# Will this change to a Trainium2 kernel pass its check?

The kernel runs 4 model parts in a row (deberta, vae, musicgen, opt350) on the 8 cores of one Trainium2 chip. It is written with Tile and Bass and kept as a source tree under src/, which a build step joins into one file. The check builds it, runs it in the instruction-level simulator with the race detector on, and compares the outputs with a reference. The source before the change passes.

## The change

~~~diff
--- a/src/deberta/ffn.py
+++ b/src/deberta/ffn.py
@@ -75,7 +75,7 @@
             ready.append(residual(k, s, m, bank, "b_down", d.x1, d))
         s.pe.last(*d.w_down, *d.hid)
         squared = square(k, s, d.work, d.sq, PARTS, centre(k, s, d.z, d.zb, d.work, 6, ready, PARTS))
-        dve.after(*deviation(k, s, d.sq, d.stat[:], 7, PARTS, squared, lambda: keep_warm(k, 5, 11)))
+        dve.after(*deviation(k, s, d.sq, d.stat[:], 7, PARTS, squared, lambda: keep_warm(k, 5, 20)))
         c, y = own(d.work[:]), own(d.y0T[:])
         spread = own(d.stat[:].unsqueeze(1)).to_broadcast([128, 2, *c.shape[2:]])
         rooted = [dve.up(nc.vector.tensor_tensor(c[:, b:b + 2], c[:, b:b + 2], spread, ALU.mult)) for b in (0, 2)]
--- a/src/musicgen/attention.py
+++ b/src/musicgen/attention.py
@@ -73,7 +73,7 @@
         s.act.last(m.hT, m.small, k.mp.cols, k.consts.eps, k.arena.psum, m.kT, m.s, m.p, m.soft)
 def to_memory(k, m):
     with k.sections.open("m_cross") as s:
-        keep_warm(k, 7, 12)
+        keep_warm(k, 7, 4)
         ready = normed(k, s, m, "c", project_out(k, s, m.got[0], m.w["o"], 12))
         kept = list(project(k, s, m, ready, ((4, "cq", m.qT, False),)))
         attend(k, s, m, m.ckT, m.cv, m.mix[1], False, kept)
--- a/src/musicgen/memory.py
+++ b/src/musicgen/memory.py
@@ -3,12 +3,12 @@
 def keys_and_values(k, m):
     nc = k.nc
     with k.sections.open("m_memory") as s:
-        ps = k.arena.bank_bf(1)[:, 0:MB * T].rearrange("p (a t) -> p a t", t=T)
+        ps = k.arena.bank_bf(4)[:, 0:MB * T].rearrange("p (a t) -> p a t", t=T)
         for a in range(MB):
             mm = nc.tensor.transpose(ps[:, a, :], m.mem[:, 128 * a:128 * a + 128], k.consts.eye[:])
         s.dve.after(s.pe, s.pe.up(mm))
         s.pe.after(s.dve, s.dve.up(nc.vector.tensor_copy(m.memT[:], ps)))
-        out = k.arena.bank(2)
+        out = k.arena.bank(5)
         accumulate(nc, out[:, 0:T], [(m.w["ck"][:, a, :], m.memT[:, a, :]) for a in range(MB)])
         s.dve.after(s.pe, s.pe.up(accumulate(nc, out[:, 128:256], [(m.memT[:, a, :], m.w["cv"][:, a, :]) for a in range(MB)])))
         s.dve.up(nc.vector.tensor_copy(m.ckT[:], out[:, 0:T]))
--- a/src/schedule.py
+++ b/src/schedule.py
@@ -21,7 +21,7 @@
 from src.opt350 import layer as opt350
 from src.opt350.config import VECTORS as OPT_VECTORS
 from src.opt350.plan import Plan as OptPlan
-from src.vae import conv, edges
+from src.vae import conv, edges, fuse
 from src.vae import layer as vae
 from src.vae import output as vae_output
 from src.vae.config import VECTORS as VAE_VECTORS
@@ -52,19 +52,26 @@
         for p in (k.vp, k.mp, k.op):
             p.turn(7)
         turn_back.finish(k, d)
+        fuse.first(k, e)
         k.stream.hold(e.norms[0].got[:])
         musicgen.load(k, m, "o")
     def second():
+        fuse.second(k, e)
+        turn_back.turn(k, d)
         k.stream.hold(e.norms[1].got[:])
-        opt350.load(k, o, "k_past", "v_past")
+        opt350.load(k, o, "k_past")
     def third():
         k.stream.hold(e.got_x[:])
-        musicgen.load(k, m, "co", "up", "down")
+        musicgen.load(k, m, "co")
+        opt350.load(k, o, "v_past")
+        musicgen.load(k, m, "up")
     return first, second, third
 def beside_musicgen(k, d, m, o, only):
     def first():
+        memory.keys_and_values(k, m)
         opt_attention.turn_keys(k, o, 0)
         k.stream.hold(m.got[0][:])
+        musicgen.load(k, m, "down")
         opt350.load(k, o, "up")
     def second():
         opt_attention.turn_keys(k, o, 1)
@@ -98,8 +105,6 @@
         vae.run(k, e, d.y0T, beside_vae(k, d, e, m, o))
         opt_attention.clear(k, o)
         only = dict(cond=nc.sync.partition_id() == 0)
-        turn_back.turn(k, d)
-        memory.keys_and_values(k, m)
         opt_attention.turn_keys(k, o, 2)
         k.stream.hold(e.rows[:])
         opt350.load(k, o, "q", "k", "v", "o")
--- a/src/vae/layer.py
+++ b/src/vae/layer.py
@@ -16,12 +16,10 @@
         x.gather_each(4, lambda r: got[0][:, r, :], v.norms[0].pay[:])
         tables.load(k, tables.SILU)
         beside[0]()
-        fuse.first(k, v)
         conv.prepare(k, v)
         conv.first(k, v, y0T)
         x.gather(0, got[1][:], v.norms[1].pay[:])
         beside[1]()
-        fuse.second(k, v)
         conv.second(k, v, y0T)
         x.gather(1, got[2][:, :, 0:STATS], v.norms[2].pay[:, 0:STATS])
         x.gather(2, v.got_x[:].rearrange("p r b t -> p r (b t)"), v.x1b[:].rearrange("p b t -> p (b t)"))
~~~

## Review

The diff moves calls in src/schedule.py between hooks and the main sequence, so the first question is which order the old schedule gives around its hunks: what stands before and after memory.keys_and_values, turn_back.turn and the loads of musicgen and opt350?

~~~text
$ cat -n src/schedule.py | sed -n '40,119p'
40	        self.parity_g = self.rank_g % 2
41	def params(k, stream, layer, prefix, names, slot):
42	    vectors = [(n, k.ins[prefix + n] if n != "time" else k.ins[prefix + n][0, :]) for n in names]
43	    return Params(k, layer, vectors, PARAMS + 512 * slot, stream)
44	def small_loads(k):
45	    k.consts.load_rest(k.stream)
46	    k.vp = params(k, k.stream, "v", "vae_", VAE_VECTORS, 1)
47	    k.mp = params(k, k.stream, "m", "musicgen_", MUSICGEN_VECTORS, 2)
48	    k.op = params(k, k.stream, "o", "opt350_", OPT_VECTORS, 3)
49	def beside_vae(k, d, e, m, o):
50	    def first():
51	        k.consts.cast()
52	        for p in (k.vp, k.mp, k.op):
53	            p.turn(7)
54	        turn_back.finish(k, d)
55	        k.stream.hold(e.norms[0].got[:])
56	        musicgen.load(k, m, "o")
57	    def second():
58	        k.stream.hold(e.norms[1].got[:])
59	        opt350.load(k, o, "k_past", "v_past")
60	    def third():
61	        k.stream.hold(e.got_x[:])
62	        musicgen.load(k, m, "co", "up", "down")
63	    return first, second, third
64	def beside_musicgen(k, d, m, o, only):
65	    def first():
66	        opt_attention.turn_keys(k, o, 0)
67	        k.stream.hold(m.got[0][:])
68	        opt350.load(k, o, "up")
69	    def second():
70	        opt_attention.turn_keys(k, o, 1)
71	        k.stream.hold(m.got[1][:])
72	        deberta.store_output(k, d, only)
73	    def third():
74	        k.stream.hold(m.got_tail[:])
75	        opt350.load(k, o, "down")
76	    return first, second, third
77	def last_stores(k, m, e, only):
78	    vae_output.store_output(k, e, only)
79	    musicgen_output.store(k, m)
80	def run(tc, ins, outs):
81	    with ExitStack() as stack:
82	        stack.enter_context(tc.manual_schedule())
83	        k = Kernel(tc, ins, outs, stack)
84	        nc = k.nc
85	        d, e, m, o = DebertaPlan(k.arena), VaePlan(k.arena), MusicgenPlan(k.arena), OptPlan(k.arena)
86	        k.read_index()
87	        k.consts.load_eye(k.start)
88	        deberta_load.first(k, d)
89	        keep_warm(k, 4, 7, k.consts.ones)
90	        tables.load(k, tables.LN_EXP)
91	        k.dp = params(k, k.side, "d", "deberta_", DEBERTA_VECTORS, 0)
92	        deberta.project_and_mix(k, d, lambda: small_loads(k))
93	        vae.load(k, e, "c1", "c2", *"kvqo")
94	        k.dp.turn(7)
95	        edges.load(k, e)
96	        heads = lambda: musicgen.load(k, m, "mem", "ck", "cv", "q", "k", "v", "cq")
97	        deberta.feed_forward(k, d, heads, conv.tokens, e.norms[0].pay)
98	        vae.run(k, e, d.y0T, beside_vae(k, d, e, m, o))
99	        opt_attention.clear(k, o)
100	        only = dict(cond=nc.sync.partition_id() == 0)
101	        turn_back.turn(k, d)
102	        memory.keys_and_values(k, m)
103	        opt_attention.turn_keys(k, o, 2)
104	        k.stream.hold(e.rows[:])
105	        opt350.load(k, o, "q", "k", "v", "o")
106	        homes = [deberta.home(d), vae_output.home(e)]
107	        musicgen.run(k, m, e.rows, o.xT, homes, beside_musicgen(k, d, m, o, only))
108	        ride = m.y2[:], m.y2_mine[:], "R p c -> S (R p) c"
109	        opt350.run(k, o, lambda: musicgen_output.fold_rows(k, m), ride, lambda: last_stores(k, m, e, only))
~~~

Lines 98-107 of src/schedule.py show that memory.keys_and_values stood before musicgen.run, after vae.run; the change puts it first inside beside_musicgen's first hook. Which banks does keys_and_values in src/musicgen/memory.py write?

~~~text
$ cat -n src/musicgen/memory.py | sed -n '1,30p'
1	from src.common.gemm import accumulate
2	from src.musicgen.config import MB, T
3	def keys_and_values(k, m):
4	    nc = k.nc
5	    with k.sections.open("m_memory") as s:
6	        ps = k.arena.bank_bf(1)[:, 0:MB * T].rearrange("p (a t) -> p a t", t=T)
7	        for a in range(MB):
8	            mm = nc.tensor.transpose(ps[:, a, :], m.mem[:, 128 * a:128 * a + 128], k.consts.eye[:])
9	        s.dve.after(s.pe, s.pe.up(mm))
10	        s.pe.after(s.dve, s.dve.up(nc.vector.tensor_copy(m.memT[:], ps)))
11	        out = k.arena.bank(2)
12	        accumulate(nc, out[:, 0:T], [(m.w["ck"][:, a, :], m.memT[:, a, :]) for a in range(MB)])
13	        s.dve.after(s.pe, s.pe.up(accumulate(nc, out[:, 128:256], [(m.memT[:, a, :], m.w["cv"][:, a, :]) for a in range(MB)])))
14	        s.dve.up(nc.vector.tensor_copy(m.ckT[:], out[:, 0:T]))
15	        s.dve.up(nc.vector.tensor_copy(m.cv[:], out[:, 128:256]))
16	        s.pe.last(m.mem, m.memT, m.w["ck"], m.w["cv"], k.consts.eye, k.arena.psum)
17	        s.dve.last(m.memT, m.ckT, m.cv, k.arena.psum)
~~~

The hook of lines 64-76 in src/schedule.py is handed to musicgen.run at line 107. In src/musicgen/layer.py, where is the first hook called relative to the other sections, and what stands ahead of and behind it?

~~~text
$ cat -n src/musicgen/layer.py | sed -n '1,60p'
1	from src.common.exchange import Exchange
2	from src.musicgen import attention, mlp, output
3	def load(k, m, *names):
4	    for n in names:
5	        if n == "mem":
6	            k.stream.load(m.mem, (m.mem[:], k.ins["musicgen_mem"][:, :]))
7	        else:
8	            k.stream.rows(m.w[n], k.ins["musicgen_w_" + n][:, :])
9	def run(k, m, source, xT, homes, beside):
10	    with Exchange(k, [m.got[0][:], m.got[1][:], m.got_tail[:], m.got_rows[:], *(h[0] for h in homes)], 4 + len(homes)) as x:
11	        attention.to_itself(k, m, source)
12	        x.gather(0, m.got[0][:], m.mix[0][:], hold=True)
13	        x.collect(4, homes[:1])
14	        beside[0]()
15	        attention.to_memory(k, m)
16	        x.gather(1, m.got[1][:], m.mix[1][:], hold=True)
17	        x.collect(5, homes[1:])
18	        beside[1]()
19	        mlp.expand(k, m)
20	        x.gather(2, m.got_tail[:], m.tail[:].rearrange("p a t -> p (a t)"), hold=True)
21	        beside[2]()
22	        mlp.contract(k, m)
23	        x.scatter(3, m.got_rows[:], m.part[:], "R (S p) c -> S (R p) c", p=16)
24	    output.take_tail(k, m, xT)
~~~

Line 14 of src/musicgen/layer.py calls the hook after attention.to_itself and before attention.to_memory, whose section m_cross opens with the changed keep_warm. Lines 6 and 11 of src/musicgen/memory.py use banks 1 and 2, after the change 4 and 5; the lines show s.pe.last and s.dve.last over the psum arena. Which banks do the sections of src/musicgen/attention.py use, and where are ckT and cv read?

~~~text
$ cat -n src/musicgen/attention.py | sed -n '1,80p'
1	from concourse import mybir
2	from src.common import rows
3	from src.common.softmax import soften
4	from src.common.warm import keep_warm
5	from src.musicgen.config import KB, SCALE, T
6	ALU, ACT = mybir.AluOpType, mybir.ActivationFunctionType
7	def project(k, s, m, ready, jobs):
8	    nc = k.nc
9	    for a in range(KB):
10	        s.pe.after(*ready[a])
11	        for bank, w, out, rowwise in jobs:
12	            lhsT, rhs = (m.hT[:, a, :], m.w[w][:, a, :]) if rowwise else (m.w[w][:, a, :], m.hT[:, a, :])
13	            mm = nc.tensor.matmul(k.arena.bank(bank)[:, 0:T], lhsT, rhs, start=a == 0, stop=a == KB - 1)
14	            if a == KB - 1:
15	                s.pe.up(mm)
16	    for i, (bank, w, out, rowwise) in enumerate(jobs):
17	        e = s.dve if i % 2 == 0 else s.act
18	        e.after(s.pe, s.pe.n - len(jobs) + 1 + i)
19	        copy = nc.vector.tensor_copy if i % 2 == 0 else nc.scalar.copy
20	        yield e, e.up(copy(out[:], k.arena.bank(bank)[:, 0:T]))
21	def attend(k, s, m, kT, v, mix, masked, kept):
22	    nc, bank = k.nc, k.arena.bank
23	    pe, dve = s.pe, s.dve
24	    heads = [slice(64 * h, 64 * h + 64) for h in range(2)]
25	    for step in kept[:2]:
26	        pe.after(*step)
27	    scores = [bank(2 + h)[:, 0:T] for h in range(2)]
28	    at = [pe.up(nc.tensor.matmul(scores[h], m.qT[rows_, :], kT[rows_, :], start=True, stop=True)) for h, rows_ in enumerate(heads)]
29	    keep_warm(k, 7, 9)
30	    finished = soften(k, s, scores, m.p, m.soft, SCALE, at, (k.consts.causal32, m.s) if masked else None)
31	    ps = k.arena.bank_bf(6)[:, 0:2 * T].rearrange("p (h t) -> p h t", h=2)
32	    for step in kept[2:]:
33	        pe.after(*step)
34	    for h in range(2):
35	        pe.after(dve, finished[h])
36	        mm = nc.tensor.transpose(ps[:, h, :], m.p[:, h, :], k.consts.eye[:])
37	    dve.after(pe, pe.up(mm))
38	    pe.after(dve, dve.up(nc.vector.tensor_copy(m.pT[:], ps)))
39	    for h, rows_ in enumerate(heads):
40	        mm = nc.tensor.matmul(bank(7)[rows_, 0:T], v[:, rows_], m.pT[:, h, :], start=True, stop=True)
41	    dve.after(pe, pe.up(mm))
42	    dve.up(nc.vector.tensor_copy(mix[:], bank(7)[:, 0:T]))
43	def project_out(k, s, got, w, warm):
44	    steps = []
45	    for n in range(2):
46	        for r in range(8):
47	            mm = k.nc.tensor.matmul(k.arena.bank(n), got[:, r, :], w[:, r, 512 * n:512 * n + 512], start=False, stop=r == 7, skip_group_check=True)
48	        steps.append((s.pe, s.pe.up(mm)))
49	    keep_warm(k, 7, warm)
50	    return steps
51	def normed(k, s, m, which, ready, then=None, between=None):
52	    banks = [k.arena.bank(n) for n in range(2)]
53	    parts = [(x, m.xn[:, 512 * n:512 * n + 512]) for n, x in enumerate(banks)]
54	    return turned(k, s, m, which, rows.normalize(k, s, list(zip(banks, ready)), parts, m.small, then, between))
55	def turned(k, s, m, which, parts, same=False):
56	    return rows.turn(k, s, m.xn, m.hT, k.mp.span("g_" + which, KB), k.mp.span("b_" + which, KB), parts, (2, 3), same)
57	def finish(k, s, m, pe, dve, act):
58	    s.pe.last(m.xn, m.hT, k.consts.eye, k.arena.psum, *pe)
59	    s.dve.last(m.xn, m.hT, m.small, k.mp.cols, k.arena.psum, *dve)
60	    s.act.last(m.xn, m.hT, m.small, k.mp.cols, k.consts.eps, k.arena.psum, *act)
61	def to_itself(k, m, source):
62	    nc = k.nc
63	    with k.sections.open("m_self") as s:
64	        for n in range(2):
65	            nc.tensor.matmul(k.arena.bank(n), k.consts.eye[:], source[:], start=True, stop=True)
66	        keep_warm(k, 7, 6)
67	        parts = rows.normalize(k, s, [(source[:], None)], [(source[:], m.xn[:, 0:512])], m.small)
68	        ready = turned(k, s, m, "a", parts, same=True)
69	        kept = list(project(k, s, m, ready, ((4, "q", m.qT, False), (5, "k", m.kT, False), (6, "v", m.v, True))))
70	        attend(k, s, m, m.kT, m.v, m.mix[0], True, kept)
71	        s.pe.last(source, m.xn, m.hT, k.consts.eye, k.arena.psum, m.w["q"], m.w["k"], m.w["v"], m.qT, m.kT, m.v, m.p, m.pT)
72	        s.dve.last(source, m.xn, m.hT, m.small, k.mp.cols, k.arena.psum, m.qT, m.v, m.s, m.p, m.pT, m.soft, m.mix[0], k.consts.all32)
73	        s.act.last(m.hT, m.small, k.mp.cols, k.consts.eps, k.arena.psum, m.kT, m.s, m.p, m.soft)
74	def to_memory(k, m):
75	    with k.sections.open("m_cross") as s:
76	        keep_warm(k, 7, 12)
77	        ready = normed(k, s, m, "c", project_out(k, s, m.got[0], m.w["o"], 12))
78	        kept = list(project(k, s, m, ready, ((4, "cq", m.qT, False),)))
79	        attend(k, s, m, m.ckT, m.cv, m.mix[1], False, kept)
80	        finish(k, s, m, (m.w["o"], m.w["cq"], m.got[0], m.qT, m.ckT, m.cv, m.p, m.pT),
~~~

Lines 65 and 47 of src/musicgen/attention.py show banks 0 and 1 opened by the residual and added to with start=False, so banks 0 and 1 stay live across the hook; m_self copies banks 4 and 5 out at lines 16-20, awaited at lines 25-26. Open hazards: the address sharing of mem, memT, ckT, cv, ck, the down and v_past tiles, and turn_back.turn, which now runs earlier, in the second vae hook. Where are the arena placements in src/musicgen/plan.py?

~~~text
$ grep -rnE 'arena\.(tile|at|place|alloc|sbuf|view|[a-z_]+)\(|^class |^def .*(turn_keys|clear|keep_warm)' src/musicgen/plan.py
4:class Plan:
~~~

That pattern showed only line 4 of src/musicgen/plan.py, class Plan, and no placement. The placements of src/musicgen/plan.py must be in the body of its class Plan. At which offsets does src/musicgen/plan.py place its tiles?

~~~text
$ grep -rnE '[ =(](place|tile|take|put|at|region|arena|a|t)\(|[0-9]{5,6}|KB_|PARAMS' src/musicgen/plan.py
7:        self.w = {n: at(f"m_w_{n}", [128, KB, 128], BF, o + 2_048 * i) for i, n in enumerate(("q", "k", "v", "cq"))}
9:        self.w |= {n: at(f"m_w_{n}", [128, MB, 128], BF, o + 1_536 * i) for i, n in enumerate(("ck", "cv"))}
11:        self.w |= {n: at(f"m_w_{n}", [128, KB, DIM], BF, o + 16_384 * i) for i, n in enumerate(("o", "co"))}
13:        self.w["up"] = at("m_w_up", [128, KB, HID], BF, o)
14:        self.mem = at("m_mem", [128, MEM], BF, o + 8_192)
15:        self.memT = at("m_memT", [128, MB, T], BF, o + 9_728)
16:        self.ckT = at("m_ckT", [128, T], BF, o + 11_264)
17:        self.cv = at("m_cv", [128, 128], BF, o + 11_520)
18:        self.w["down"] = at("m_w_down", [128, HB, DIM], BF, MUSICGEN_DOWN)
20:        self.x = at("m_x", [T, DIM], F32, o)
21:        self.xn = at("m_xn", [T, DIM], BF, o + 4_096)
22:        self.hT = at("m_hT", [128, KB, T], BF, o + 6_144)
24:        self.qT = at("m_qT", [128, T], BF, o)
25:        self.kT = at("m_kT", [128, T], BF, o + 256)
26:        self.v = at("m_v", [128, 128], BF, o + 512)
27:        self.s = at("m_s", [T, 2, T], F32, o + 768)
28:        self.p = at("m_p", [T, 2, T], BF, o + 1_792)
29:        self.pT = at("m_pT", [T, 2, T], BF, o + 2_304)
32:        self.small = at("m_small", [128, 24], F32, o + 7_424)
33:        self.soft = at("m_soft", [128, 4, 2], F32, o + 7_520)
35:        self.hid = at("m_hid", [128, HB, T], BF, o)
36:        self.part = at("m_part", [T, DIM], BF, o + 1_024)
37:        self.tail = at("m_tail", [128, KB, TAIL], BF, o + 3_072)
38:        self.got_tail = at("m_got_tail", [128, 8, KB * TAIL], BF, o + 3_456)
40:        self.got_rows = at("m_got_rows", [128, DIM], BF, o)
41:        self.y2_mine = at("m_y2_mine", [16, DIM], BF, MUSICGEN_WORK + 6_144)
42:        self.y2 = at("m_y2", [128, DIM], BF, MUSICGEN_WORK + 4_096)
~~~

Lines 7-42 of src/musicgen/plan.py give most offsets relative to o; ckT lies at o + 11264 and mem at o + 8192, while only names of bases such as MUSICGEN_DOWN and MUSICGEN_WORK appear. Which numeric bases do these and the neighbours have over all of src/, so that the late readers of mem, ck, cv can be laid against what is loaded meanwhile?

~~~text
$ grep -rnE '^ +o = |^[A-Z0-9_]*(MUSICGEN|OPT|VAE|DEBERTA|ARENA|PARAMS|WORK|WEIGHTS|KEYS|PAST|BASE)[A-Z0-9_, ]* = ' src
src/opt350/plan.py:14:        o = OPT_WORK
src/deberta/plan.py:9:        o = DEBERTA_TOKENS
src/deberta/plan.py:45:        o = DEBERTA_TOKENS
src/musicgen/plan.py:19:        o = MUSICGEN_WORK
src/vae/plan.py:25:        o = VAE_WORK
src/common/map.py:1:PARAMS = 5_376
src/common/map.py:3:VAE_WEIGHTS = 7_936
src/common/map.py:4:MUSICGEN_WORK = VAE_WEIGHTS
src/common/map.py:5:OPT_WORK = 33_408
src/common/map.py:6:DEBERTA_UP = VAE_WEIGHTS + 40_960
src/common/map.py:7:OPT_WEIGHTS = DEBERTA_UP
src/common/map.py:8:MUSICGEN_DOWN = OPT_WEIGHTS + 16_384
src/common/map.py:9:DEBERTA_DOWN = DEBERTA_UP + 36_864
src/common/map.py:10:VAE_WORK = DEBERTA_DOWN
src/common/map.py:11:DEBERTA_TOKENS = DEBERTA_DOWN + 36_864
src/common/map.py:12:OPT_DOWN = DEBERTA_TOKENS
src/common/map.py:13:OPT_TURNED = DEBERTA_TOKENS + 8_192
src/common/map.py:15:DEBERTA_HEADS = DEBERTA_TOKENS + 30_720
src/common/map.py:16:MUSICGEN_WEIGHTS = DEBERTA_HEADS
~~~

The bases in src/common/map.py give OPT_WEIGHTS = 7936 + 40960 = 48896 and MUSICGEN_DOWN = 48896 + 16384 = 65280; the relative o of ck, cv and mem is still unprinted. Where does o advance in the plans, and at which offsets do the opt350 tiles lie, among them those that line 105 of src/schedule.py loads before the moved readers?

~~~text
$ grep -rnE '\bo \+= |, o = |at\(f?"o(pt)?_' src
src/opt350/plan.py:6:        at, o = arena.place, OPT_WEIGHTS
src/opt350/plan.py:7:        self.w = {n: at(f"o_w_{n}", [128, KB, 128], BF, o + 2_048 * i) for i, n in enumerate("qkv")}
src/opt350/plan.py:8:        self.w["o"] = at("o_w_o", [128, DIM], BF, o + 6_144)
src/opt350/plan.py:9:        self.w["up"] = at("o_w_up", [128, KB, HID], BF, o + 8_192)
src/opt350/plan.py:10:        self.w["down"] = at("o_w_down", [128, HB, DIM], BF, OPT_DOWN)
src/opt350/plan.py:11:        self.k_past = at("o_k_past", [128, B // 2, 2, 128], BF, o + 24_576)
src/opt350/plan.py:12:        self.v_past = at("o_v_past", [128, B // 2, 2, 128], BF, o + 30_720)
src/opt350/plan.py:13:        self.kT = at("o_kT", [128, B // 2, 2, 128], BF, OPT_TURNED)
src/opt350/plan.py:15:        self.xT = at("o_xT", [128, KB, B], BF, o)
src/opt350/plan.py:16:        self.q = at("o_q", [128, B], F32, o + 384)
src/opt350/plan.py:17:        self.k = at("o_k", [128, B], F32, o + 480)
src/opt350/plan.py:18:        self.v = at("o_v", [128, B], F32, o + 576)
src/opt350/plan.py:19:        self.q_two = at("o_q_two", [128, B, 2], F32, o + 672)
src/opt350/plan.py:20:        self.qk = at("o_qk", [128, B, 2], F32, o + 864)
src/opt350/plan.py:21:        self.q_diag = at("o_q_diag", [128, B, 2 * B], BF, o + 1_056)
src/opt350/plan.py:22:        o += 3_360
src/opt350/plan.py:23:        self.p = at("o_p", [2 * B, PAST + 1], F32, o)
src/opt350/plan.py:24:        self.p16 = at("o_p16", [2 * B, PAST], BF, o + 544)
src/opt350/plan.py:25:        self.pT = at("o_pT", [128, 2, 2 * B], BF, o + 1_216 + 6_912)
src/opt350/plan.py:26:        self.new = at("o_new", [2 * B, B], F32, o + 896)
src/opt350/plan.py:27:        self.small = at("o_small", [128, 4], F32, o + 992)
src/opt350/plan.py:28:        self.ones = at("o_ones", [128, 1], F32, o + 1_024)
src/opt350/plan.py:29:        self.vnew = at("o_vnew", [128, B], F32, o + 1_056)
src/opt350/plan.py:30:        self.mix = at("o_mix", [128, B], BF, o + 1_152)
src/opt350/plan.py:31:        self.part = [at(f"o_part{i}", [128, KB, B], BF, o + 1_216 + 384 * i) for i in range(2)]
src/opt350/plan.py:32:        self.got = [at(f"o_got{i}", [128, 8, KB * B], BF, o + 1_984 + 3_072 * i) for i in range(2)]
src/opt350/plan.py:33:        o += 8_320
src/opt350/plan.py:34:        self.z = at("o_z", [128, KB, B], F32, o)
src/opt350/plan.py:35:        self.work = at("o_work", [128, KB, B], F32, o + 768)
src/opt350/plan.py:36:        self.x1 = at("o_x1", [128, KB, B], F32, o + 1_536)
src/opt350/plan.py:37:        self.sq = at("o_sq", [128, KB, B], BF, o + 2_304)
src/opt350/plan.py:38:        self.zb = at("o_zb", [128, KB, B], BF, OPT_WORK + 2_400)
src/opt350/plan.py:39:        self.x1b = at("o_x1b", [128, KB, B], BF, o + 2_688)
src/opt350/plan.py:40:        self.stat = at("o_stat", [128, B], F32, o + 3_072)
src/opt350/plan.py:41:        self.hid = at("o_hid", [128, HB, B], BF, o + 3_264)
src/opt350/plan.py:42:        self.y = at("o_y", [B, DIM], BF, OPT_WORK)
src/deberta/plan.py:18:        o += 30_720
src/deberta/plan.py:20:        o += 6_912
src/deberta/plan.py:22:        o += 5_120
src/deberta/plan.py:26:        o += 8_320
(60 lines in all)
~~~

Lines 6-12 of src/opt350/plan.py place q, k, v, o at 48896 to 57088, up from 57088, v_past from 79616; no o assignment of src/musicgen/plan.py is among the 40 printed lines, so the bases of ck and mem stay open. In src/musicgen/plan.py, on which bases do ck, cv, mem, ckT, co and up stand?

~~~text
$ cat -n src/musicgen/plan.py | sed -n '1,43p'
1	from src.common.arena import BF, F32
2	from src.common.map import MUSICGEN_DOWN, MUSICGEN_WEIGHTS, MUSICGEN_WORK
3	from src.musicgen.config import DIM, HB, HID, KB, MB, MEM, T, TAIL
4	class Plan:
5	    def __init__(self, arena):
6	        at, o = arena.place, MUSICGEN_WEIGHTS
7	        self.w = {n: at(f"m_w_{n}", [128, KB, 128], BF, o + 2_048 * i) for i, n in enumerate(("q", "k", "v", "cq"))}
8	        o += 8_192
9	        self.w |= {n: at(f"m_w_{n}", [128, MB, 128], BF, o + 1_536 * i) for i, n in enumerate(("ck", "cv"))}
10	        o += 3_072
11	        self.w |= {n: at(f"m_w_{n}", [128, KB, DIM], BF, o + 16_384 * i) for i, n in enumerate(("o", "co"))}
12	        o += 32_768
13	        self.w["up"] = at("m_w_up", [128, KB, HID], BF, o)
14	        self.mem = at("m_mem", [128, MEM], BF, o + 8_192)
15	        self.memT = at("m_memT", [128, MB, T], BF, o + 9_728)
16	        self.ckT = at("m_ckT", [128, T], BF, o + 11_264)
17	        self.cv = at("m_cv", [128, 128], BF, o + 11_520)
18	        self.w["down"] = at("m_w_down", [128, HB, DIM], BF, MUSICGEN_DOWN)
19	        o = MUSICGEN_WORK
20	        self.x = at("m_x", [T, DIM], F32, o)
21	        self.xn = at("m_xn", [T, DIM], BF, o + 4_096)
22	        self.hT = at("m_hT", [128, KB, T], BF, o + 6_144)
23	        o += 8_192
24	        self.qT = at("m_qT", [128, T], BF, o)
25	        self.kT = at("m_kT", [128, T], BF, o + 256)
26	        self.v = at("m_v", [128, 128], BF, o + 512)
27	        self.s = at("m_s", [T, 2, T], F32, o + 768)
28	        self.p = at("m_p", [T, 2, T], BF, o + 1_792)
29	        self.pT = at("m_pT", [T, 2, T], BF, o + 2_304)
30	        self.mix = [at(f"m_mix{i}", [128, T], BF, o + 2_816 + 256 * i) for i in range(2)]
31	        self.got = [at(f"m_got{i}", [128, 8, T], BF, o + 3_328 + 2_048 * i) for i in range(2)]
32	        self.small = at("m_small", [128, 24], F32, o + 7_424)
33	        self.soft = at("m_soft", [128, 4, 2], F32, o + 7_520)
34	        o += 7_552
35	        self.hid = at("m_hid", [128, HB, T], BF, o)
36	        self.part = at("m_part", [T, DIM], BF, o + 1_024)
37	        self.tail = at("m_tail", [128, KB, TAIL], BF, o + 3_072)
38	        self.got_tail = at("m_got_tail", [128, 8, KB * TAIL], BF, o + 3_456)
39	        o += 7_296
40	        self.got_rows = at("m_got_rows", [128, DIM], BF, o)
41	        self.y2_mine = at("m_y2_mine", [16, DIM], BF, MUSICGEN_WORK + 6_144)
42	        self.y2 = at("m_y2", [128, DIM], BF, MUSICGEN_WORK + 4_096)
~~~

With MUSICGEN_WEIGHTS 153344, ck and cv end at 153344 + 8192 + 3072 = 164608, mem starts at 197376 + 8192 = 205568 and cv ends at 209152; the opt350 tiles loaded earlier, at 48896 to 85760, miss them. The turn_back.turn and fuse calls in the vae hooks stay open. Which sections and bf16 banks do they and turn_keys use, and where is the opening of a section defined?

~~~text
$ grep -rnE 'sections\.open\("|bank_bf\(|def (open|turn|turn_keys|hold|keep_warm)\(|turn_back' src
src/opt350/tail.py:33:    with k.sections.open("o_mix") as s:
src/opt350/tail.py:42:    with k.sections.open("o_ffn") as s:
src/opt350/tail.py:59:    with k.sections.open("o_result") as s:
src/opt350/tail.py:64:            ps = k.arena.bank_bf(4 + half)[0:B, 0:512]
src/opt350/attention.py:10:def turn_keys(k, o, j):
src/opt350/attention.py:13:        ps = k.arena.bank_bf(3).rearrange("p (i l t) -> p i l t", i=4, l=2)
src/opt350/attention.py:62:    ps = k.arena.bank_bf(5)[:, 0:4 * B].rearrange("p (l c) -> p l c", l=2)
src/deberta/layer.py:21:    with k.sections.open("d_out_up") as s:
src/deberta/turn_back.py:7:    with k.sections.open("d_finish") as s:
src/deberta/turn_back.py:17:def turn(k, d):
src/deberta/turn_back.py:19:    with k.sections.open("d_turn_back") as s:
src/deberta/turn_back.py:21:            ps = k.arena.bank_bf(p)[0:HALF, 0:KB * 128]
src/deberta/attention.py:52:        return self.arena.bank_bf(bank)[:, 0:128 * n].rearrange("p (a t) -> p a t", t=128)
src/deberta/attention.py:53:    def turn(self, u):
src/deberta/attention.py:77:        ps = self.arena.bank_bf(6)[p0:128, 512:640]
src/deberta/attention.py:89:        ps = self.arena.bank_bf(0)[:, 0:KB * 2 * HALF].rearrange("p (a h t) -> p a h t", h=2, t=HALF)
src/deberta/attention.py:129:        ps = backwards(self.arena.bank_bf(6)[rows, 512:640])
src/deberta/attention.py:163:    with k.sections.open("d_attend") as s:
src/deberta/attention.py:174:    with k.sections.open("d_attend_end") as s:
src/deberta/ffn.py:67:    with k.sections.open("d_down") as s:
src/deberta/qkv.py:11:    def turn(self, i):
src/deberta/qkv.py:15:        ps = self.k.arena.bank_bf(i % 4)[:, 0:DIM].rearrange("p (a t) -> p a t", t=128)
src/deberta/qkv.py:38:        ps = self.k.arena.bank_bf(bank)
src/deberta/qkv.py:95:    with k.sections.open("d_project") as s:
src/musicgen/output.py:6:    with k.sections.open("m_tail") as s:
src/musicgen/output.py:17:    with k.sections.open("m_fold") as s:
src/musicgen/mlp.py:12:    with k.sections.open("m_mlp") as s:
src/musicgen/mlp.py:54:    with k.sections.open("m_parts") as s:
src/musicgen/memory.py:5:    with k.sections.open("m_memory") as s:
src/musicgen/memory.py:6:        ps = k.arena.bank_bf(1)[:, 0:MB * T].rearrange("p (a t) -> p a t", t=T)
src/musicgen/attention.py:31:    ps = k.arena.bank_bf(6)[:, 0:2 * T].rearrange("p (h t) -> p h t", h=2)
src/musicgen/attention.py:63:    with k.sections.open("m_self") as s:
src/musicgen/attention.py:75:    with k.sections.open("m_cross") as s:
src/vae/fuse.py:6:def turn(k, s, w, wT, jobs):
src/vae/fuse.py:9:        ps = k.arena.bank_bf(bank).rearrange("p (m c) -> p m c", m=2)
src/vae/fuse.py:32:    with k.sections.open("v_fuse0") as s:
src/vae/fuse.py:47:    with k.sections.open("v_fuse1") as s:
src/vae/fuse.py:59:    with k.sections.open("v_fuse2") as s:
src/vae/conv.py:12:    with k.sections.open("v_ends") as s:
src/vae/attention.py:12:        ps = k.arena.bank_bf(bank).rearrange("p (r c) -> p r c", r=2)
(54 lines in all)
~~~

The result places turn_keys on bank 3 (src/opt350/attention.py line 13), not 0, 1, 4 or 5, and turn_back.turn on bf16 banks p at line 21 of src/deberta/turn_back.py; the definition of open did not print in the lines shown. Which banks p, source and destination does turn use, now that line 101's call runs before conv.second?

~~~text
$ cat -n src/deberta/turn_back.py | sed -n '1,40p'
1	from concourse import mybir
2	from src.deberta.config import HALF, KB
3	from src.deberta.steps import scale_block
4	ALU = mybir.AluOpType
5	def finish(k, d):
6	    nc, first = k.nc, lambda t: t.rearrange("p b (h t) -> p b h t", h=2)[:, :, :, 0:16]
7	    with k.sections.open("d_finish") as s:
8	        c, stat = first(d.work[:, 0:4, :]), first(d.stat[:].unsqueeze(1))
9	        s.dve.up(nc.vector.tensor_tensor(c, c, stat.to_broadcast([128, 4, 2, 16]), ALU.mult))
10	        rest = d.work[:, 4:KB, :]
11	        s.dve.up(nc.vector.tensor_tensor(rest, rest, d.stat[:].unsqueeze(1).to_broadcast(list(rest.shape)), ALU.mult))
12	        s.dve.after(s.dve)
13	        for b in range(KB):
14	            out, value = (first(d.y0T[:])[:, b], c[:, b]) if b < 4 else (d.y0T_rest[:, b - 4, :], d.work[:, b, :])
15	            scale_block(k, s.dve, s.act, out, value, k.dp.col("g_m", b), k.dp.col("b_m", b))
16	        s.dve.last(d.work, d.stat, d.y0T, d.y0T_rest, k.dp.cols)
17	def turn(k, d):
18	    nc, source = k.nc, lambda m: d.y0T[:, m, :] if m < 4 else d.y0T_rest[:, m - 4, :]
19	    with k.sections.open("d_turn_back") as s:
20	        for p in range(2):
21	            ps = k.arena.bank_bf(p)[0:HALF, 0:KB * 128]
22	            for m in range(KB):
23	                mm = nc.tensor.transpose(ps[:, 128 * m:128 * m + 128], source(m)[:, HALF * p:HALF * p + HALF], k.consts.eye[:])
24	            s.act.after(s.pe, s.pe.up(mm))
25	            s.act.up(nc.scalar.copy(d.y0[:, p, :], ps))
26	        s.pe.last(d.y0T, d.y0T_rest, k.arena.psum, k.consts.eye)
27	        s.act.last(d.y0, k.arena.psum)
~~~

Lines 18-25 of src/deberta/turn_back.py show turn writing banks 0 and 1 from y0T and y0T_rest, copied by act into d.y0; the place of d.y0 was not shown. The hunk of src/schedule.py puts this into the second vae hook, called as beside[1]() between conv.first and conv.second. Does src/vae/conv.py leave data in banks 0 or 1 across that point, and who reads y0T there?

~~~text
$ cat -n src/vae/conv.py | sed -n '1,80p'
1	from concourse import mybir
2	from src.common import tables
3	from src.vae import edges, fuse, groupnorm
4	from src.vae.config import KB, MINE, RUN
5	ALU, ACT = mybir.AluOpType, mybir.ActivationFunctionType
6	def runs(t):
7	    return t.rearrange("p b (u t) -> p b u t", u=2)
8	def tokens(y0T):
9	    return y0T[:, 0:min(KB, y0T.shape[1]), :].rearrange("p b (h t) -> p b h t", h=2)[:, :, :, 16:80]
10	def first_ends(k, v, y0T):
11	    g = v.norms[0]
12	    with k.sections.open("v_ends") as s:
13	        edges.put(k, s, g, tokens(y0T))
14	        s.pool.last(y0T, g.pay)
15	def prepare(k, v):
16	    nc = k.nc
17	    nc.vector.tensor_tensor(v.b_time[:], k.vp.span("b_c1c", KB), k.vp.span("time", KB), ALU.add)
18	    nc.vector.tensor_reduce(v.valid[:], v.edge[:], mybir.AxisListType.X, ALU.add)
19	def convolve(k, v, n, src, keep, finish):
20	    nc, g = k.nc, v.norms[n]
21	    gain, bias = (k.vp.span(name + "_r" + str(n + 1), KB) for name in ("g", "b"))
22	    with k.sections.open(f"v_conv{n}") as s:
23	        pe, act, dve = s.pe, s.act, s.dve
24	        edges.mask(k, s.pool, v, g, (0, 1), nc.gpsimd)
25	        done = groupnorm.combine(k, s, v, n, gain, bias, lambda: fuse.in_gap(k, v, s, n))
26	        edges.pick(k, s, v, g)
27	        act.after(dve, done)
28	        own = []
29	        for b in range(KB):
30	            out = v.h[:, b, :, 1:RUN + 1]
31	            own.append(act.up(nc.scalar.activation(out, src[:, b], ACT.Silu, bias=g.b[:, b:b + 1], scale=g.a[:, b:b + 1])))
32	            if b == 1:
33	                ends = edges.activate(k, s, v, g)
34	        def step(m, j, a, start, stop):
35	            ps = k.arena.bank(m)[:, 0:MINE]
36	            return nc.tensor.matmul(ps, v.w_c[n][:, j, a, 128 * m:128 * m + 128], v.h[:, a, :, j:j + RUN], start=start, stop=stop)
37	        if n == 1:
38	            tables.load(k, tables.LN_EXP)
39	        for a in range(KB):
40	            pe.after(act, own[a])
41	            for m in range(KB):
42	                step(m, 1, a, a == 0, False)
43	        pe.after(dve, ends)
44	        for m in range(KB):
45	            for a in range(KB):
46	                for j in (0, 2):
47	                    mm = step(m, j, a, False, a == KB - 1 and j == 2)
48	            pe.up(mm)
49	            keep(s, m, k.arena.bank(m)[:, 0:MINE])
50	        s.pe.last(v.w_c[n], v.h, g.got, k.consts.all32, k.arena.psum)
51	        s.pool.last(g.got, v.edge, v.picked)
52	        s.dve.last(g.got)
53	        s.act.last(v.h, v.ends, g.a, g.b)
54	        groupnorm.combined(s, g, v.edge, v.picked, v.ends, v.valid, v.h, k.vp.cols, k.arena.psum)
55	        finish(s)
56	def first(k, v, y0T):
57	    g = v.norms[1]
58	    def keep(s, m, ps):
59	        s.act.after(s.pe)
60	        s.dve.after(s.act, s.act.up(k.nc.scalar.activation(v.y[:, m, :], ps, ACT.Identity, bias=v.b_time[:, m:m + 1], accum_out=g.pay[:, m:m + 1])))
61	        s.dve.up(k.nc.vector.tensor_tensor_reduce(v.junk[:, 1, m, :], v.y[:, m, :], v.y[:, m, :], 1.0, 0.0, ALU.mult, ALU.add, g.pay[:, KB + m:KB + m + 1]))
62	    def finish(s):
63	        s.pool.after(s.act)
64	        edges.put(k, s, g, runs(v.y[:]))
65	        s.pool.last(v.y, g.pay)
66	        s.act.last(y0T, v.y, v.b_time, g.pay, k.arena.psum)
67	        s.dve.last(v.y, v.junk, g.pay)
68	    convolve(k, v, 0, tokens(y0T), keep, finish)
69	def second(k, v, y0T):
70	    g, x = v.norms[2], tokens(y0T)
71	    def keep(s, m, ps):
72	        pair = lambda t: t.rearrange("p (u t) -> p u t", u=2)
73	        s.dve.after(s.pe)
74	        s.act.after(s.dve, s.dve.up(k.nc.vector.scalar_tensor_tensor(
75	            pair(v.x1[:, m, :]), pair(ps), k.vp.col("b_c2c", m), x[:, m], ALU.add, ALU.add, accum_out=g.pay[:, m:m + 1])))
76	        s.pool.after(s.dve)
77	        s.act.up(k.nc.scalar.activation(v.junk[:, 0, m, :], v.x1[:, m, :], ACT.Square, accum_out=g.pay[:, KB + m:KB + m + 1]))
78	        s.pool.up(k.nc.gpsimd.tensor_copy(v.x1b[:, m, :], v.x1[:, m, :]))
79	    def finish(s):
80	        s.pool.last(v.x1, v.x1b)
~~~

The last lines show conv results copied out of each bank by keep, and banks restarted at a == 0 in the next conv, so nothing of conv.first stays in banks 0 or 1 for turn_back.turn to destroy; y0T is read in conv.second through x at line 75 and turn only reads it. Place of d.y0 and the rule of sections.open were not read. Does the changed kernel pass?

## Verdict

1. The change moves keys_and_values into the musicgen gap between m_self and m_cross (src/musicgen/layer.py 11-15), turn_back.turn before conv.second, shifts loads, and changes warm-up lengths.
2. Weightiest risk: banks. m_self puts the residual in banks 0 and 1 (src/musicgen/attention.py 64-65) and project_out adds to it with start=False (line 47). The old bank 1 would destroy it; the new banks 4 and 5 do not. Their m_self results are copied out and awaited by pe (lines 16-20, 25-26). turn_keys uses bank 3. Closed for the banks.
3. Addresses: ck starts at 161536 and cv ends at 209152; the opt350 tiles q, k, v, o, up, k_past, v_past lie in 48896-85760, down starts at 65280, outside the late-read tiles. Against opt350 this is closed.
4. ckT and cv are written by dve before m_cross; pe waits on the later dve copy of qT (attention.py 25-28, 78-79). This is likely closed, if semaphores span program order.
5. turn_back.turn uses banks 0 and 1; conv.first empties its banks in keep (src/vae/conv.py 49, 56-61) and conv.second restarts them at lines 40-42. It only reads y0T. Closed for banks.
6. Open: the address of d.y0 against live vae tiles, the rule of sections.open, the banks of v_fuse1, and the queue order behind the new loads. Each is weighed as unlikely to fire.

Forecast: passes.

## The check

~~~text
tile_stack_deberta_vae_musicgen_opt350.py: 49 modules, 2196 lines
Relative error of output 0 in the simulator: 2.824e-03
Relative error of output 1 in the simulator: 3.828e-03
Relative error of output 2 in the simulator: 4.706e-03
Relative error of output 3 in the simulator: 8.278e-03
1 passed
~~~

## What the pass rests on

The check passed, which leaves d.y0's address and sections.open unread. The choice with most weight in the read lines is the bank of keys_and_values, since banks 0 and 1 carry the residual. How are bank and bank_bf defined in src/common/arena.py: one tensor with views, or separate tensors?

~~~text
$ grep -rnE 'psum|bank|def |tensor' src/common/arena.py
8:    def __init__(self):
11:    def __init__(self, tc, stack):
15:        stack.enter_context(self.nc.sbuf_tensor("arena", [128, SIZE + slack], mybir.dt.uint8))
17:        self.parts = [stack.enter_context(self.nc.psum_tensor(f"psum{a}", [128, (b - a) * BANK], F32)) for a, b in zip(PARTS, ends)]
18:        self.psum = Psum()
19:    def place(self, name, shape, dtype, offset):
24:        return self.nc.alloc_sbuf_tensor_at(name, shape, dtype, offset=self.base + offset)
25:    def part(self, i):
27:    def bank(self, i, n=1):
30:        if self.part(i) not in self.psum.touched:
31:            self.psum.touched.append(self.part(i))
33:    def bank_bf(self, i, n=1):
34:        return self.bank(i, n).bitcast(BF)
~~~

Lines 33-34 of src/common/arena.py show bank_bf as a bitcast of bank, so for a given bank both are views of the same PSUM tensor, and a read through the other view likely raises no conflict of tensors. With the transposes alone back in bank 1, line 10 of src/musicgen/memory.py still makes pe wait for the dve copy. Does the lost residual then show as wrong values?

Bank 4 for the transposes in keys_and_values guards the residual that m_self puts in bank 1 (src/musicgen/attention.py lines 64-65) and that project_out in m_cross adds to with start=False at line 47. The section now runs between the two. With the transposes in bank 1, MB * T bf16 columns of memory overwrite part of the residual. Line 10 of memory.py still orders the copy before later pe work, so no race is expected; the musicgen output should carry wrong values.

~~~diff
--- a/src/musicgen/memory.py
+++ b/src/musicgen/memory.py
@@ -3,7 +3,7 @@
 def keys_and_values(k, m):
     nc = k.nc
     with k.sections.open("m_memory") as s:
-        ps = k.arena.bank_bf(4)[:, 0:MB * T].rearrange("p (a t) -> p a t", t=T)
+        ps = k.arena.bank_bf(1)[:, 0:MB * T].rearrange("p (a t) -> p a t", t=T)
         for a in range(MB):
             mm = nc.tensor.transpose(ps[:, a, :], m.mem[:, 128 * a:128 * a + 128], k.consts.eye[:])
         s.dve.after(s.pe, s.pe.up(mm))
~~~

Likely wrong values: the kernel should build and run with no race report, and the comparison should fail on the musicgen output with a relative error far above the 8.278e-03 seen, likely above 1e-1.

~~~text
tile_stack_deberta_vae_musicgen_opt350.py: 49 modules, 2196 lines
Relative error of output 0 in the simulator: 2.824e-03
Relative error of output 1 in the simulator: 3.828e-03
Relative error of output 2 in the simulator: 5.068e-01
Relative error of output 3 in the simulator: 7.187e-01
E   AssertionError: relative error 5.068494e-01 > 2e-2 in output 2
E   assert 0.5068494297136983 < 0.02
1 failed
~~~

## Why

In src/musicgen/attention.py, m_self writes the residual into banks 0 and 1 (lines 64-65), and project_out in m_cross adds to those banks with start=False (line 47). The change moves keys_and_values between these sections and its banks from 1 and 2 to 4 and 5, so the residual survives. With only the transposes put back in bank 1, the kernel ran to the comparison and failed there: output 2 rose from 4.706e-03 to 5.068e-01, output 3 from 8.278e-03 to 7.187e-01. The runs do not isolate bank 5, the moved turn_back.turn and fuse calls, or the reordered loads. Here, transposes in bank 1 between the residual's write and project_out gave wrong values; keys_and_values before m_self on banks 1 and 2, or after m_self on banks 4 and 5, passed.

Read before the verdict: src/schedule.py:40-119, src/musicgen/memory.py:1-30, src/musicgen/layer.py:1-60, src/musicgen/attention.py:1-80, src/musicgen/plan.py:1-43, src/deberta/turn_back.py:1-40, src/vae/conv.py:1-80.
